# Will this change to a Trainium2 kernel pass its check?

The kernel runs 3 model parts in a row (eva02, sana, gemma270) on the 8 cores of one Trainium2 chip. It is written with Tile and Bass and kept as a source tree under src/, which a build step joins into one file. The check builds it, runs it in the instruction-level simulator with the race detector on, and compares the outputs with a reference. The source before the change passes.

## The change

~~~diff
--- a/src/eva02/layer.py
+++ b/src/eva02/layer.py
@@ -72,7 +72,7 @@
     rope.combine(m, L, "k", 1, 4, act)
     norm_in.turn_weight_parts(m, L, "v", 7, act)
     m.preload("Exp")
-def rest(m, L, cols, rows, with_half, beside_norm):
+def rest(m, L, cols, rows, with_half, beside_norm, at_end):
     clear_old(m, L)
     marks = project.project(m, L)
     project.moments(m, L, marks)
@@ -84,14 +84,16 @@
     L.zh_at, L.zhT_at = {}, {}
     hidden.normalize(m, L, 1)
     ffn.begin_down(m, rows, 2)
-    beside_norm()
+    back = beside_norm()
     warm.keep(m, 6, 3, L.half_at[1])
     hidden.turned(m, L, 1, cols, (4, 5, 6), (m.act, m.dve, m.act))
+    back()
     hidden.normalize(m, L, 0)
     own_turned = lambda half: half == 0 and hidden.turned(m, L, 0, cols, (7, 4, 5), (m.act, m.dve, m.act))
     marks = ffn.down(m, L, 1, 0, own_turned)
     part_at = pair.send_sums(m, "part", L.part_peer, L.part, C.SPANS, marks, 0)
     m.stream.hold("s_q0", part_at)
     marks = ffn.down(m, L, 0, 2)
+    at_end()
     L.y_at = pair.finish(m, L.x1, L.part_peer, part_at, L.y, C.SPANS, marks, 2, with_half)
 
--- a/src/eva02/project.py
+++ b/src/eva02/project.py
@@ -10,7 +10,6 @@
         a, b = half * 512, half * 512 + 512
         dense.begin(m, half, 512, rows.row("eva02_b_o", a, b), (0, m.const["eye"], L.own[:, a:b]))
     beside()
-    warm.keep(m, 6, 6)
 def project(m, L):
     marks = []
     views = [m.stream.use(f"e_o{i}") for i in range(3)]
--- a/src/gemma270/cache.py
+++ b/src/gemma270/cache.py
@@ -1,11 +1,13 @@
 from src.common import turn
 from src.gemma270 import config as C
 GROUPS = [(b, t, min(t + 4, C.TILES)) for b in range(C.SEQS) for t in range(0, C.TILES, 4)]
-def turn_keys(m, L, group, bank, lane):
+def turn_keys(m, L, group, bank):
     b, t0, t1 = GROUPS[group]
     sources = [L.k[:, b, t, f, :] for t in range(t0, t1) for f in range(2)]
     done = turn.blocks(m, bank, sources, [L.kv_at["k", b]])
     src = m.psum.half_words(bank, len(sources) * 128)
     dst = L.k[:, b, t0:t1, :, :].rearrange("p t f e -> p (t f e)")
-    L.keys_at = getattr(L, "keys_at", []) + [turn.out_plain(m, lane, dst, src, bank, done)]
+    def back(lane):
+        L.keys_at = getattr(L, "keys_at", []) + [turn.out_plain(m, lane, dst, src, bank, done)]
+    return back
 
--- a/src/sana/layer.py
+++ b/src/sana/layer.py
@@ -1,26 +1,31 @@
 from src.common import pair, warm
 from src.sana import config as C, ffn, mix, norm_in, project, qkv
-def to_norm(m, L, cols, rows, beside_norm, beside_state):
+def to_shares(m, L, cols, rows, beside_norm):
     L.m1.close(C.EPS)
-    qkv.begin(m, rows)
+    qkv.begin(m, rows, ("k", 2), ("v", 0))
     beside_norm()
-    warm.keep(m, 7, 2, L.m1.joined)
+    warm.keep(m, 3, 4)
     norm_in.turned(m, L, cols)
     m.dve.mark(m.nc.vector.memset(L.part, 0.0))
     qkv.keys(m, L, rows)
     qkv.values(m, L, rows)
     qkv.state(m, L)
-    got = mix.trade(m, L)
-    mix.total(m, L, got)
+    L.shares_at = mix.trade(m, L)
+def from_shares(m, L, cols, rows, beside_state, beside_norm):
+    mix.total(m, L, L.shares_at)
     qkv.queries(m, L, cols)
     beside_state()
-    warm.keep(m, 7, 6)
     project.begin(m, L, rows, 0, 1)
     mix.shares(m, L, lambda: project.begin(m, L, rows, 2))
     ffn.clear_old(m, L)
     project.project(m, L)
-def from_norm(m, L, cols, rows):
+    back = beside_norm()
+    warm.keep(m, 1, 3)
+    project.close(m, L)
+    warm.keep(m, 1, 2, L.m2.joined)
     project.turned(m, L, cols)
+    back()
+    m.stream.hold("s_down1", L.peer_at)
     ffn.up(m, L, cols)
     part_at = pair.send_sums(m, "s_part", L.part_peer, L.sent, C.SPANS, ffn.down(m, L, rows, 1, 4), 4)
     L.y_at = pair.finish(m, L.x1, L.part_peer, part_at, L.y, C.SPANS, ffn.down(m, L, rows, 0, 0), 0)
--- a/src/sana/project.py
+++ b/src/sana/project.py
@@ -1,5 +1,5 @@
 from concourse import mybir
-from src.common import dense, turn, warm
+from src.common import dense, turn
 from src.common.norm import Moments
 from src.sana import config as C
 OP = mybir.AluOpType
@@ -20,9 +20,8 @@
         m.act.wait(L.m2.piece(c, m.psum.bank(bank, C.CHUNK), done))
         L.x1_at.append(m.act.mark(m.nc.scalar.copy(L.x1[:, a:b], m.psum.bank(bank, C.CHUNK))))
         m.bank_free(L.x1_at[-1], bank)
-    warm.keep(m, 1, 4)
+def close(m, L):
     L.m2.close(C.EPS)
-    warm.keep(m, 1, 2, L.m2.joined)
 def turned(m, L, cols):
     m.act.wait(cols.ready)
     m.dve.wait(cols.ready, *L.x1_at)
--- a/src/sana/qkv.py
+++ b/src/sana/qkv.py
@@ -7,8 +7,8 @@
 OPEN = [("k", 0), ("k", 1), ("k", 2), ("v", 0)]
 def term(rows, n, c):
     return rows.row(f"sana_b_{n}", c * C.CHUNK, (c + 1) * C.CHUNK)
-def begin(m, rows):
-    for n, c in OPEN:
+def begin(m, rows, *which):
+    for n, c in which:
         dense.begin(m, BANKS[n] + c, C.CHUNK, term(rows, n, c))
 def chunk(m, L, rows, n, c):
     w = m.stream.use(f"s_{n}{c}")
--- a/src/schedule.py
+++ b/src/schedule.py
@@ -1,5 +1,5 @@
 from concourse import mybir
-from src.common import consts, order
+from src.common import consts, order, warm
 from src.common.arena import Shelf
 from src.common.exchange import Exchange
 from src.common.machine import Machine
@@ -8,7 +8,7 @@
 from src.eva02.plan import Plan as EvaPlan, loads as eva_loads
 from src.gemma270 import cache, layer as gemma, tables as gemma_tables
 from src.gemma270.plan import Plan as GemmaPlan, cols as gemma_cols, load_cache, loads as gemma_loads
-from src.sana import layer as sana, norm_in
+from src.sana import layer as sana, norm_in, qkv as sana_qkv
 from src.sana.plan import Plan as SanaPlan, loads as sana_loads
 EVA_COLS = [("eva02_g_m", 8), ("eva02_b_m", 8), ("eva02_g_hid", 11), ("eva02_b_hid", 11), ("eva02_b_q", 1), ("eva02_b_k", 1), ("eva02_b_v", 1)]
 SANA_COLS = [("sana_g_a", 9), ("sana_b_a", 9), ("sana_g_m", 9), ("sana_b_m", 9), ("sana_b_q", 9), ("sana_b_mup", 12)]
@@ -59,35 +59,39 @@
         load_cache(m, G, "k", E.early_free)
         load_cache(m, G, "v", [], [0])
         m.sp.wait(hello)
-        turn_keys = lambda groups, banks, lane=m.act: [cache.turn_keys(m, G, n, bank, lane) for n, bank in zip(groups, banks)]
-        project.trade(m, E, rows, lambda: turn_keys((0, 1, 2, 3), (2, 3, 4, 5), m.dve))
+        def turn_keys(groups, banks, *lanes):
+            back = [cache.turn_keys(m, G, n, bank) for n, bank in zip(groups, banks)]
+            return lambda: [write(lane) for write, lane in zip(back, lanes)]
+        project.trade(m, E, rows, lambda: turn_keys((0, 1), (2, 3), m.dve, m.act)())
+        scols.turn(4)
+        gcols.turn(5)
         m.sp.wait(E.recv_at)
         m.stream.issue(upto="e_down3")
-        scols.turn(3)
-        gcols.turn(4)
-        eva02.rest(m, E, cols, rows, lambda half, mark: norm_in.moments(m, S, half, mark), lambda: turn_keys([4], [7]))
+        with_half = lambda half, mark: norm_in.moments(m, S, half, mark)
+        at_end = lambda: (sana_qkv.begin(m, rows, ("k", 0), ("k", 1)), warm.keep(m, 6, 3))
+        eva02.rest(m, E, cols, rows, with_half, lambda: turn_keys([2], [7], m.act), at_end)
         load_cache(m, G, "v", [E.own_free], [1])
         m.stream.issue(upto="s_up0")
-    with m.section("sana"):
+    with m.section("sana_shares"):
         m.preload("Gelu_apprx_tanh")
         there = []
         def beside_norm():
             there.append(m.exchange.to_first("y0", y0_all, E.y, E.y_at))
-            turn_keys((5, 6), (6, 7))
-        def beside_state():
-            turn_keys((7, 8, 9), (4, 5, 3), m.dve)
-            gemma_tables.build(m, G, gcols)
-        sana.to_norm(m, S, scols, rows, beside_norm, beside_state)
-        m.stream.issue()
+            turn_keys((3, 4), (6, 7), m.act, m.act)()
+        sana.to_shares(m, S, scols, rows, beside_norm)
     with tc.manual_schedule(engines={mybir.EngineType.SP}):
-        last_sections(m, E, S, G, scols, rows, outs, there, y0_all, y1_all)
-def last_sections(m, E, S, G, scols, rows, outs, there, y0_all, y1_all):
+        last_sections(m, E, S, G, scols, gcols, rows, turn_keys, outs, there, y0_all, y1_all)
+def last_sections(m, E, S, G, scols, gcols, rows, turn_keys, outs, there, y0_all, y1_all):
     nc, wait = m.nc, m.exchange
     with m.section("y0_there"):
         wait.await_at_first(there[0], y0_all)
+        wait.pass_after(wait.sent["shares"], y0_all)
     store(nc, m.pid, outs[0], y0_all, E.y)
-    with m.section("sana_ffn"):
-        sana.from_norm(m, S, scols, rows)
+    with m.section("sana_state"):
+        beside_state = lambda: gemma_tables.build(m, G, gcols)
+        sana.from_shares(m, S, scols, rows, beside_state, lambda: turn_keys([5], [7], m.act))
+        m.stream.issue()
+        turn_keys((6, 7, 8, 9), (3, 7, 4, 5), m.act, m.dve, m.act, m.dve)()
     with m.section("gemma270_scores"):
         m.preload("Exp")
         there.append(wait.to_first("y1", y1_all, S.y, S.y_at))
~~~

## Review

The diff splits qkv.begin in src/sana/qkv.py into named parts and moves ("k", 0) and ("k", 1) into the end of the eva02 section, while OPEN still lists four pairs. Which banks do those pairs take, and does anything else in the file still read OPEN?

~~~text
$ cat -n src/sana/qkv.py | sed -n '1,80p'
1	from concourse import mybir
2	from src.common import dense
3	from src.sana import config as C
4	ACT = mybir.ActivationFunctionType
5	OP = mybir.AluOpType
6	BANKS = {"k": 0, "v": 3}
7	OPEN = [("k", 0), ("k", 1), ("k", 2), ("v", 0)]
8	def term(rows, n, c):
9	    return rows.row(f"sana_b_{n}", c * C.CHUNK, (c + 1) * C.CHUNK)
10	def begin(m, rows):
11	    for n, c in OPEN:
12	        dense.begin(m, BANKS[n] + c, C.CHUNK, term(rows, n, c))
13	def chunk(m, L, rows, n, c):
14	    w = m.stream.use(f"s_{n}{c}")
15	    bias = None if (n, c) in OPEN else term(rows, n, c)
16	    done = dense.group(m, BANKS[n] + c, C.CHUNK, lambda k: L.hT[:, k, :], lambda k: w[:, k, :], range(C.KT), bias, lambda k: L.hT_at[k], first=bias is not None)
17	    m.stream.done(f"s_{n}{c}", done)
18	    return done
19	def keys(m, L, rows):
20	    for c in range(C.CHUNKS):
21	        m.act.wait(chunk(m, L, rows, "k", c))
22	        mark = m.act.mark(m.nc.scalar.activation(L.k[:, c * C.CHUNK : (c + 1) * C.CHUNK], m.psum.bank(c, C.CHUNK), ACT.Relu, bias=m.const["zero"][:, 0:1]))
23	        m.bank_free(mark, c)
24	    L.k_at = mark
25	def values(m, L, rows):
26	    m.dve.mark(m.nc.vector.memset(L.v[:, :, C.HEAD : C.WITH_SUM], 1.0))
27	    for c in range(C.CHUNKS):
28	        m.dve.wait(chunk(m, L, rows, "v", c))
29	        src = m.psum.bank(3 + c, C.CHUNK).rearrange("p (h e) -> p h e", e=C.HEAD)
30	        mark = m.dve.mark(m.nc.vector.tensor_copy(L.v[:, c * 12 : (c + 1) * 12, 0 : C.HEAD], src))
31	        m.bank_free(mark, 3 + c)
32	    L.v_at = mark
33	def state(m, L):
34	    m.pe.wait(L.k_at, L.v_at)
35	    m.bank_wait(6)
36	    for h in range(C.HEADS):
37	        g, j = divmod(h, 4)
38	        out = m.psum.bank(6)[32 * j : 32 * j + 32, g * C.WITH_SUM : (g + 1) * C.WITH_SUM]
39	        inst = m.nc.tensor.matmul(out, L.k[:, h * 32 : h * 32 + 32], L.v[:, h, :], start=True, stop=True)
40	    m.dve.wait(m.pe.mark(inst))
41	    L.part_at = m.dve.mark(m.nc.vector.tensor_copy(L.part[:, 0 : C.STATE], m.psum.bank(6, C.STATE)))
42	    m.bank_free(L.part_at, 6)
43	def queries(m, L, cols):
44	    L.qT_at = []
45	    for c in range(C.CHUNKS):
46	        w = m.stream.use(f"s_q{c}")
47	        done = dense.turned(m, c, lambda k, t: w[:, k, t * 128 : (t + 1) * 128], lambda k: L.hT[:, k, :], range(3), range(C.KT))
48	        m.stream.done(f"s_q{c}", done)
49	        m.act.wait(done, cols.ready)
50	        for t in range(3):
51	            src = m.psum.bank(c)[:, t * 128 : (t + 1) * 128]
52	            mark = m.act.mark(m.nc.scalar.activation(L.qT[:, c * 3 + t, :], src, ACT.Relu, bias=cols.col("sana_b_q", c * 3 + t), scale=1.0))
53	        m.bank_free(mark, c)
54	        L.qT_at.append(mark)
~~~

Keys take banks 0 to 2 and values banks 3 to 5; chunk still skips first for the pairs in OPEN (lines 7, 15 and 16), so ("v", 0) stays begun in bank 3. The diff puts warm.keep(m, 3, 4) after that begin, with beside_norm() between them. Where is keep defined and what bank does each call name, over all of src?

~~~text
$ grep -rnE 'def keep|warm\.keep|def bank_wait|def bank_free|def begin|def group|dense\.begin' src
src/sana/layer.py:7:    warm.keep(m, 7, 2, L.m1.joined)
src/sana/layer.py:17:    warm.keep(m, 7, 6)
src/sana/project.py:7:def begin(m, L, rows, *chunks):
src/sana/project.py:12:        dense.begin(m, BANKS[c], C.CHUNK, rows.row("sana_b_o", a, b), *y)
src/sana/project.py:23:    warm.keep(m, 1, 4)
src/sana/project.py:25:    warm.keep(m, 1, 2, L.m2.joined)
src/sana/qkv.py:10:def begin(m, rows):
src/sana/qkv.py:12:        dense.begin(m, BANKS[n] + c, C.CHUNK, term(rows, n, c))
src/common/warm.py:1:def keep(m, bank, count, *after):
src/common/machine.py:73:    def bank_wait(self, bank):
src/common/machine.py:75:    def bank_free(self, mark, *banks):
src/common/dense.py:1:def group(m, bank, cols, lhs, rhs, tiles, bias=None, ready=lambda k: None, first=True, last=True):
src/common/dense.py:13:def begin(m, bank, cols, *terms):
src/eva02/layer.py:14:def begin(m, L):
src/eva02/layer.py:23:    warm.keep(m, 7, 6, m.const["hot_at"])
src/eva02/layer.py:28:        warm.keep(m, 7, count)
src/eva02/layer.py:88:    warm.keep(m, 6, 3, L.half_at[1])
src/eva02/project.py:11:        dense.begin(m, half, 512, rows.row("eva02_b_o", a, b), (0, m.const["eye"], L.own[:, a:b]))
src/eva02/project.py:13:    warm.keep(m, 6, 6)
src/eva02/ffn.py:9:def begin(m, L, rows, *chunks):
src/eva02/ffn.py:12:            dense.begin(m, bank, C.CHUNK, term(rows, name, c))
src/eva02/ffn.py:13:def begin_down(m, rows, base):
src/eva02/ffn.py:15:        dense.begin(m, base + half, 512, rows.row("eva02_b_down", half * 512, half * 512 + 512))
src/eva02/qkv.py:28:def keep_v(m, L, g, lane):
~~~

The list puts keep at src/common/warm.py line 1. On the changed tree keep names, among others, bank 3 in sana to_shares, bank 1 twice in from_shares and bank 6 in the eva02 end. What does keep write into its bank, with start set or not, and over which columns?

~~~text
$ cat -n src/common/warm.py | sed -n '1,30p'
1	def keep(m, bank, count, *after):
2	    m.pe.wait(*after)
3	    m.bank_wait(bank)
4	    for _ in range(count):
5	        inst = m.nc.tensor.matmul(m.psum.bank(bank), m.const["hot"][:, 0, :], m.const["spare_row"], start=True, stop=True)
6	    m.bank_free(m.pe.mark(inst), bank)
~~~

The grep gave dense.begin at src/common/dense.py line 13 and group at line 1. Question: does begin leave its terms accumulated in the bank with start on the first one, and does group after it start afresh or add to what the bank already holds?

~~~text
$ cat -n src/common/dense.py | sed -n '1,45p'
1	def group(m, bank, cols, lhs, rhs, tiles, bias=None, ready=lambda k: None, first=True, last=True):
2	    t = m.nc.tensor
3	    out = m.psum.bank(bank, cols)
4	    if first:
5	        m.bank_wait(bank)
6	    for i, k in enumerate(tiles):
7	        m.pe.wait(ready(k))
8	        inst = t.matmul(out, lhs(k), rhs(k), start=first and i == 0, stop=last and bias is None and i == len(tiles) - 1, skip_group_check=not first)
9	    if bias is not None:
10	        hot, row = bias
11	        inst = t.matmul(out, hot, row, start=False, stop=last)
12	    return m.pe.mark(inst)
13	def begin(m, bank, cols, *terms):
14	    m.bank_wait(bank)
15	    (hot, row), *others = terms
16	    m.nc.tensor.matmul(m.psum.bank(bank, cols), hot, row, start=True, stop=False, skip_group_check=True)
17	    for at, lhs, rhs in others:
18	        m.nc.tensor.matmul(m.psum.bank(bank)[:, at : at + rhs.shape[1]], lhs, rhs, start=False, stop=False, skip_group_check=True)
19	def turned(m, bank, lhs, rhs, tiles, ks, ready=lambda k: None):
20	    m.bank_wait(bank)
21	    for i, tile in enumerate(tiles):
22	        for j, k in enumerate(ks):
23	            m.pe.wait(ready(k))
24	            w = lhs(k, tile)
25	            out = m.psum.bank(bank)[0 : w.shape[1], i * 128 : (i + 1) * 128]
26	            inst = m.nc.tensor.matmul(out, w, rhs(k), start=j == 0, stop=j == len(ks) - 1)
27	    return m.pe.mark(inst)
~~~

keep writes the whole bank with start=True (warm.py line 5) and group with first=False adds on top (dense.py line 8), so keep in bank 3 would replace the bias of ("v", 0). Those lines do not show what hot and spare_row hold. Where are spare_row, hot and sana_b_v set, and are exchange's sent and pass_after defined?

~~~text
$ grep -rnE 'spare_row|"hot"|sana_b_v|sana_b_|def pass_after|def to_first|def await_at_first|self\.sent|\.sent\[|pass_after|def peer|m2\.joined|peer_at' src
src/main.py:9:    spec |= {"sana_w_mup": (None, "hbm"), "sana_b_mup": ("hbm",), "sana_w_mdown": ("hbm", None)}
src/sana/norm_in.py:14:        m, L.m1, L.y0, L.z, L.hT, pieces, lambda k: cols.col("sana_g_a", k), lambda k: cols.col("sana_b_a", k), [(0, 8)]
src/sana/project.py:12:        dense.begin(m, BANKS[c], C.CHUNK, rows.row("sana_b_o", a, b), *y)
src/sana/project.py:25:    warm.keep(m, 1, 2, L.m2.joined)
src/sana/project.py:30:    L.h2T_at = turn.normalized(m, L.m2, L.x1, L.z, L.hT, pieces, lambda k: cols.col("sana_g_m", k), lambda k: cols.col("sana_b_m", k))
src/sana/project.py:31:    L.peer_at = m.exchange.to_peer("s_hT", L.hT_peer, L.hT, [L.h2T_at[5], L.h2T_at[8]])
src/sana/plan.py:28:        self.sent = w3.put("sent", [128, C.D], BF16)
src/sana/ffn.py:17:            ready = lambda k: L.h2T_at[k] if g == 0 else L.peer_at
src/sana/ffn.py:26:                bias = cols.col("sana_b_mup", k)[rows, :]
src/sana/ffn.py:34:        bias = rows.row("sana_b_mdown", c * C.CHUNK, (c + 1) * C.CHUNK) if g == 0 else None
src/sana/qkv.py:9:    return rows.row(f"sana_b_{n}", c * C.CHUNK, (c + 1) * C.CHUNK)
src/sana/qkv.py:52:            mark = m.act.mark(m.nc.scalar.activation(L.qT[:, c * 3 + t, :], src, ACT.Relu, bias=cols.col("sana_b_q", c * 3 + t), scale=1.0))
src/schedule.py:14:SANA_COLS = [("sana_g_a", 9), ("sana_b_a", 9), ("sana_g_m", 9), ("sana_b_m", 9), ("sana_b_q", 9), ("sana_b_mup", 12)]
src/schedule.py:15:ROWS = [("eva02_b_gate", 0, 0), ("sana_b_o", 0, 1344), ("eva02_b_up", 32, 0), ("sana_b_mdown", 32, 1344)]
src/schedule.py:16:ROWS += [("sana_b_k", 64, 0), ("sana_b_v", 64, 1152), ("eva02_b_o", 96, 0), ("eva02_b_down", 96, 1024)]
src/schedule.py:105:        wait.pass_after(G.all_at, y1_all)
src/common/warm.py:5:        inst = m.nc.tensor.matmul(m.psum.bank(bank), m.const["hot"][:, 0, :], m.const["spare_row"], start=True, stop=True)
src/common/consts.py:20:    c["hot"] = shelf.put("hot", [128, 4, 128], BF16)
src/common/consts.py:21:    c["spare_row"] = c["hot"].rearrange("p a b -> p (a b)")
src/common/consts.py:34:    hot = c["hot"]
src/common/consts.py:59:        return self.m.const["hot"][:, part // 32, :], self.t[:, col + a : col + b]
src/common/exchange.py:18:        self.sent = {}
src/common/exchange.py:33:        self.sent[name] = (here, m.nc.gpsimd.remote_dma_broadcast_local_sem_inc, None)
src/common/exchange.py:46:        self.sent[name] = (here, self.PAIR_ENGINES, None)
src/common/exchange.py:48:    def to_first(self, name, whole, in_, after):
src/common/exchange.py:58:        self.sent[name] = (here, ENGINES, None)
src/common/exchange.py:61:    def await_at_first(self, there, whole):
src/common/exchange.py:67:    def pass_after(self, mark, whole):
src/common/exchange.py:73:        self.m.pool.wait(*self.sent.values(), *arrivals)
src/gemma270/tables.py:5:    dve.wait(cols.ready, m.exchange.sent["mix"])
~~~

spare_row is the hot tile itself, reshaped (consts.py lines 20 and 21); sent is defined at exchange.py line 18 and pass_after at line 67, and sana_b_v lies in row 64 from column 1152, behind sana_b_k (schedule.py line 16). What values fill hot, so what does keep leave in bank 3?

~~~text
$ cat -n src/common/consts.py | sed -n '14,62p'
14	    c["raw"] = shelf.put("raw", [128, 256], FP32)
15	    c["eye32"] = c["raw"][:, 0:128]
16	    c["pair"] = shelf.put("pair", [128, 256], BF16)
17	    c["eye"], c["swap"] = c["pair"][:, 0:128], c["pair"][:, 128:256]
18	    for name, n, dtype in (("ones", 128, BF16), ("ones32", 128, FP32), ("zero", 8, FP32), ("minus_half", 16, FP32), ("spare", 8, FP32), ("eps_share", 1, FP32), ("eps", 1, FP32)):
19	        c[name] = shelf.put(name, [128, n], dtype)
20	    c["hot"] = shelf.put("hot", [128, 4, 128], BF16)
21	    c["spare_row"] = c["hot"].rearrange("p a b -> p (a b)")
22	def load(m, lane):
23	    table = m.nc.inline_tensor(np.concatenate([np.eye(128, dtype=np.float32), swap_matrix()], axis=1), name="eye_swap")
24	    batch = Batch(m.tc, "eye_load")
25	    batch.add(lane, m.const["raw"], table[:, :])
26	    m.preload("Sqrt")
27	    m.const["eye32_at"] = batch.all
28	def build(m):
29	    nc, c = m.nc, m.const
30	    for name, value in (("ones", 1.0), ("ones32", 1.0), ("zero", 0.0), ("minus_half", -0.5), ("eps_share", 256e-6 / 640), ("eps", 1e-6)):
31	        c["ones_at"] = m.pool.mark(nc.gpsimd.memset(c[name], value))
32	    m.pool.wait(c["ones_at"])
33	    m.pool.mark(nc.gpsimd.tensor_tensor(c["spare"][:, 0:1], c["ones32"][:, 0:1], c["minus_half"][:, 0:1], OP.pow))
34	    hot = c["hot"]
35	    m.dve.wait(m.dve.mark(nc.vector.memset(hot, 0.0)))
36	    for i in range(4):
37	        c["hot_at"] = m.dve.mark(nc.vector.memset(hot[32 * i : 32 * i + 1, i, :], 1.0))
38	    m.act.wait(c["eye32_at"])
39	    c["eye_at"] = m.act.mark(nc.scalar.copy(c["pair"], c["raw"]))
40	class Rows:
41	    def __init__(self, m, shelf, width):
42	        self.m = m
43	        self.t = shelf.put("rows", [128, width], BF16)
44	        self.at = {}
45	    def clear(self):
46	        self.zeroed = self.m.pool.mark(self.m.nc.gpsimd.memset(self.t, 0.0))
47	    def load(self, lane, names):
48	        batch = Batch(self.m.tc, "rows")
49	        lane.wait(self.zeroed)
50	        for name, part, col in names:
51	            source = self.m.ins[name]
52	            n = source.shape[0]
53	            batch.add(lane, self.t[part : part + 1, col : col + n], source[:].unsqueeze(0))
54	            self.at[name] = (part, col)
55	        self.loaded = batch.all
56	    def row(self, name, a, b):
57	        part, col = self.at[name]
58	        self.m.pe.wait(self.loaded, self.m.const["hot_at"])
59	        return self.m.const["hot"][:, part // 32, :], self.t[:, col + a : col + b]
60	class Columns:
61	    def __init__(self, m, shelf, group, names):
62	        self.m, self.at, self.group = m, {}, group
~~~

The list gave the entries of sent and pass_after in src/common/exchange.py, and the diff calls pass_after with sent["shares"]. Can that key be missing, does a tuple fit pass_after, and which engine waits there?

~~~text
$ cat -n src/common/exchange.py | sed -n '14,78p'
14	    PAIR_ENGINES = 16
15	    def __init__(self, m):
16	        self.m = m
17	        self.at = 0
18	        self.sent = {}
19	    def box(self, name, shape, dtype):
20	        n = WIDTH[dtype]
21	        for d in shape[1:]:
22	            n *= d
23	        t = self.m.sbuf.place(name, shape, dtype, "mail", self.at)
24	        self.at += -(-n // 32) * 32
25	        return t
26	    def semaphores(self, name):
27	        return self.m.tc.alloc_semaphore(f"{name}_there"), self.m.tc.alloc_semaphore(f"{name}_here")
28	    def spread(self, name, out, in_, after, **pattern):
29	        m = self.m
30	        there, here = self.semaphores(name)
31	        m.pool.wait(*after)
32	        m.nc.gpsimd.remote_dma_broadcast_einops(out, in_, remote_sem=there, local_sem=here, **pattern)
33	        self.sent[name] = (here, m.nc.gpsimd.remote_dma_broadcast_local_sem_inc, None)
34	        return (there, 16, None)
35	    def hello(self, after):
36	        out = self.box("hello", [128, 8, 2], FP32)
37	        return self.spread("hello", out, self.m.const["zero"][:, 0:2], [after], repeat="R p c -> S p R c")
38	    def to_peer(self, name, out, in_, after):
39	        m, g = self.m, self.m.nc.gpsimd
40	        there, here = self.semaphores(name)
41	        m.pool.wait(*after)
42	        for arm in g.switch_core_id(n=ARMS):
43	            peer = get_hbm_peer(arm.pa)
44	            assert peer.peer_dma_mask.bit_count() == self.PAIR_ENGINES
45	            g.remote_dma(out, in_, there, here, peer.peer_pid, peer.peer_routing_id, peer.peer_dma_mask)
46	        self.sent[name] = (here, self.PAIR_ENGINES, None)
47	        return (there, self.PAIR_ENGINES, None)
48	    def to_first(self, name, whole, in_, after):
49	        m, g = self.m, self.m.nc.gpsimd
50	        there, here = self.semaphores(name)
51	        m.pool.wait(*after)
52	        for arm in g.switch_core_id(n=ARMS):
53	            rank = arm.logical % CORES
54	            if rank:
55	                g.remote_dma(whole[rank * 128 : (rank + 1) * 128, :], in_, there, here, *route_to_first(arm.logical))
56	            else:
57	                g.sem_inc(here, ENGINES)
58	        self.sent[name] = (here, ENGINES, None)
59	        m.named.append(whole)
60	        return there
61	    def await_at_first(self, there, whole):
62	        m, s = self.m, self.m.nc.sync
63	        total = (CORES - 1) * ENGINES
64	        s.wait_ge(there, (m.pid == 0) * total)
65	        s.clobber_nop([s.lower_ap(whole)])
66	        m.also[m.sp.mark(s.nop())] = [whole]
67	    def pass_after(self, mark, whole):
68	        m, s = self.m, self.m.nc.sync
69	        m.sp.wait(mark)
70	        s.keepalive_nop([s.lower_ap(whole)])
71	        m.also[m.sp.mark(s.nop())] = [whole]
72	    def settle(self, *arrivals):
73	        self.m.pool.wait(*self.sent.values(), *arrivals)
~~~

Row 0 of hot is 1.0 in its first 128 columns (consts.py lines 35 to 37), so keep in bank 3 leaves 1.0 in columns 0 to 127 and no bias. pass_after accepts a mark on sync, but those lines did not show the key "shares". Who sends "shares", where are stream use, issue and hold defined, and which other banks does sana take?

~~~text
$ grep -rnE '"shares"|def (use|issue|hold|done|state|blocks|normalized|finish|send_sums|close|piece)\(|BANKS|dense\.turned\(|bank_wait\(|turn\.(blocks|normalized)\(|pieces = |to_peer\(|spread\(' src
src/sana/mix.py:6:    return m.exchange.spread("shares", L.shares, L.part, [L.part_at], rearrange="R p (S c) -> S p R c")
src/sana/mix.py:11:    L.state_at = m.exchange.spread("state", L.state, L.total, [m.dve.mark(inst)], repeat="R p c -> S p (R c)")
src/sana/mix.py:18:        m.bank_wait(j)
src/sana/mix.py:33:        turned = turn.blocks(m, bank, [L.mix[:, k * 128 : (k + 1) * 128] for k in range(a, b)], [mark])
src/sana/norm_in.py:12:    pieces = [((0, 1, 2, 3), 4, m.act), ((4, 5, 6, 7), 5, m.dve)]
src/sana/norm_in.py:13:    L.hT_at = turn.normalized(
src/sana/project.py:6:BANKS = (6, 7, 0)
src/sana/project.py:12:        dense.begin(m, BANKS[c], C.CHUNK, rows.row("sana_b_o", a, b), *y)
src/sana/project.py:15:    for c, bank in enumerate(BANKS):
src/sana/project.py:29:    pieces = [((0, 1, 2), 4, m.act), ((3, 4, 5), 5, m.dve), ((6, 7, 8), 6, m.act)]
src/sana/project.py:30:    L.h2T_at = turn.normalized(m, L.m2, L.x1, L.z, L.hT, pieces, lambda k: cols.col("sana_g_m", k), lambda k: cols.col("sana_b_m", k))
src/sana/project.py:31:    L.peer_at = m.exchange.to_peer("s_hT", L.hT_peer, L.hT, [L.h2T_at[5], L.h2T_at[8]])
src/sana/ffn.py:18:            done = dense.turned(m, bank, lambda k, t: w[:, k, t], lambda k: tokens[:, k, :], tiles, range(C.KT), ready)
src/sana/qkv.py:6:BANKS = {"k": 0, "v": 3}
src/sana/qkv.py:12:        dense.begin(m, BANKS[n] + c, C.CHUNK, term(rows, n, c))
src/sana/qkv.py:16:    done = dense.group(m, BANKS[n] + c, C.CHUNK, lambda k: L.hT[:, k, :], lambda k: w[:, k, :], range(C.KT), bias, lambda k: L.hT_at[k], first=bias is not None)
src/sana/qkv.py:33:def state(m, L):
src/sana/qkv.py:35:    m.bank_wait(6)
src/sana/qkv.py:47:        done = dense.turned(m, c, lambda k, t: w[:, k, t * 128 : (t + 1) * 128], lambda k: L.hT[:, k, :], range(3), range(C.KT))
src/common/turn.py:4:def blocks(m, bank, sources, after=()):
src/common/turn.py:6:    m.bank_wait(bank)
src/common/turn.py:30:def normalized(m, moments, x, z, out, pieces, scale, bias, again=()):
src/common/norm.py:15:    def piece(self, i, view, *after):
src/common/norm.py:19:    def close(self, eps):
src/common/warm.py:3:    m.bank_wait(bank)
src/common/stream.py:34:    def use(self, name, part=0):
src/common/stream.py:43:    def done(self, name, mark):
src/common/stream.py:45:    def hold(self, name, *marks):
src/common/stream.py:47:    def issue(self, upto=None):
src/common/order.py:2:def blocks(t):
src/common/machine.py:73:    def bank_wait(self, bank):
src/common/consts.py:87:        m.bank_wait(bank)
src/common/dense.py:5:        m.bank_wait(bank)
src/common/dense.py:14:    m.bank_wait(bank)
src/common/dense.py:20:    m.bank_wait(bank)
src/common/exchange.py:28:    def spread(self, name, out, in_, after, **pattern):
src/common/exchange.py:37:        return self.spread("hello", out, self.m.const["zero"][:, 0:2], [after], repeat="R p c -> S p R c")
src/common/exchange.py:38:    def to_peer(self, name, out, in_, after):
src/common/pair.py:3:def send_sums(m, name, box, tile, spans, marks, base):
src/common/pair.py:11:    return m.exchange.to_peer(name, box, tile, sent)
(96 lines in all)
~~~

The key "shares" is set at sana/mix.py line 6, and the bank 7 blocks do not meet banks 4 to 6 of sana/project.py line 29. src/common/stream.py holds use (line 34), hold (45) and issue (47). Now that the last issue follows from_shares in the diff, can use or hold ahead of it fail or block?

~~~text
$ cat -n src/common/stream.py | sed -n '1,75p'
1	from src.common import arena
2	from src.common.arena import BF16
3	def ktiles(w, a, b, rows=None):
4	    lo, hi = rows or (0, w.shape[0])
5	    return w[lo:hi, a:b].rearrange("(k p) n -> p k n", p=128)
6	class Load:
7	    def __init__(self, name, parts):
8	        self.name, self.parts = name, parts
9	        self.ready = self.freed = self.slot = None
10	        self.after = ()
11	class Stream:
12	    def __init__(self, m):
13	        self.m = m
14	        ring = m.sbuf.place("ring", [128, arena.SLOTS, arena.SLOT_BYTES // 2], BF16, "ring", 0)
15	        self.slots = [ring[:, i, :] for i in range(arena.SLOTS)]
16	        self.sems = [m.tc.alloc_semaphore(f"slot{i}") for i in range(arena.SLOTS)]
17	        self.level = [0] * arena.SLOTS
18	        self.loads, self.issued, self.by_name = [], 0, {}
19	    def plan(self, loads):
20	        for load in loads:
21	            i = len(self.loads)
22	            load.slot = i % arena.SLOTS
23	            self.level[load.slot] += 16 * len(load.parts)
24	            load.ready = (self.sems[load.slot], self.level[load.slot], None)
25	            self.loads.append(load)
26	            self.by_name[load.name] = load
27	    def view(self, load, part):
28	        at, shape, _ = load.parts[part]
29	        n = 1
30	        for d in shape[1:]:
31	            n *= d
32	        flat = self.slots[load.slot][0 : shape[0], at : at + n]
33	        return flat if len(shape) == 2 else flat.rearrange("p (a b) -> p a b", b=shape[2])
34	    def use(self, name, part=0):
35	        load = self.by_name[name]
36	        self.m.pe.wait(load.ready)
37	        return self.view(load, part)
38	    def use_all(self, name, n):
39	        load = self.by_name[name]
40	        self.m.pe.wait(load.ready)
41	        tiles = sum(shape[1] for _, shape, _ in load.parts)
42	        return self.slots[load.slot][:, 0 : tiles * n].rearrange("p (k n) -> p k n", n=n)
43	    def done(self, name, mark):
44	        self.by_name[name].freed = mark
45	    def hold(self, name, *marks):
46	        self.by_name[name].after = marks
47	    def issue(self, upto=None):
48	        lane = self.m.sp
49	        while self.issued < len(self.loads):
50	            i = self.issued
51	            load = self.loads[i]
52	            if i >= arena.SLOTS:
53	                lane.wait(self.loads[i - arena.SLOTS].freed)
54	            lane.wait(*load.after)
55	            for part, (_, _, source) in enumerate(load.parts):
56	                lane.e.dma_start(out=self.view(load, part), in_=source).then_inc(self.sems[load.slot], 16)
57	            self.issued += 1
58	            if load.name == upto:
59	                return
~~~

use queues a wait on PE (stream.py lines 34 to 37) and hold stores marks, so those lines show no Python failure; the sync order behind s_down1 is not shown. The diff begins banks 0 and 1 before pair.finish of eva02. Which banks does pair.py touch or free?

~~~text
$ grep -rnE 'bank|base|marks|m\.pe\.|def |skip_group|joined' src/common/pair.py
3:def send_sums(m, name, box, tile, spans, marks, base):
7:        lane.wait(marks[i])
9:        sent.append(lane.mark(copy(tile[:, a:b], m.psum.bank(base + i, b - a))))
10:        m.bank_free(sent[-1], base + i)
12:def finish(m, x, box, box_at, y, spans, marks, base, with_span=lambda i, mark: None):
17:        m.dve.wait(marks[i])
18:        out.append(m.dve.mark(v.tensor_tensor(y[:, a:b], m.psum.bank(base + i, b - a), x[:, a:b], OP.add)))
19:        m.bank_free(out[-1], base + i)
~~~

pair.finish with base 2 adds banks 2 and 3 to x, writes the sums to y and frees the banks (pair.py lines 18 and 19), so banks 0 and 1 opened by at_end are not its own; norm.py stays unread. keep restarts a begun group in bank 3 with no skip_group_check. Where in the libraries is skip_group_check handled?

~~~text
$ grep -rnE 'skip_group_check|pending_group|group_check|accumulation group|pending zero' lib/concourse
(library or docs, not printed)
~~~

The tolerance is not shown. Bank 3 decides: ("v", 0) is begun there, keep restarts it, and chunk adds without first. Open remain norm.py's banks, the group check in the libraries and the sync order behind s_down1. Does the run give wrong values?

## Verdict

1. The diff begins ("k", 0) and ("k", 1) at the eva02 end, and ("k", 2) and ("v", 0) in to_shares; there warm.keep moves from bank 7 to bank 3.
2. qkv.py lines 6 and 12 put ("v", 0) in bank 3. dense.py lines 14 to 16 write its bias there with start=True, stop=False. bank_wait does not protect it: begin frees and marks nothing.
3. keep (warm.py line 5) then writes the whole of bank 3 with start=True. consts.py lines 21 and 35 to 37 make that product 1.0 in columns 0 to 127 and 0 in the others.
4. OPEN still lists ("v", 0), so chunk passes no bias and first=False (qkv.py lines 15 and 16); group adds onto the ones (dense.py line 8). Values chunk 0 loses sana_b_v and gains 1.0 in 128 columns. These writes are PE matmuls in order, so a race is unlikely. Before, keep took bank 7, outside banks 0 to 3.
5. Closed: finish with base 2 uses banks 2 and 3 (pair.py lines 18 and 19), not 0 and 1; "shares" exists (mix.py line 6, exchange.py line 33).
6. Open: norm.py's banks, sync waits behind s_down1, the libraries' group check and the tolerance. The lost bias weighs most: y1 is likely wrong.

Forecast: wrong values.

## The check

~~~text
tile_stack_eva02_sana_gemma270.py: 43 modules, 2022 lines
Relative error of output 0 in the simulator: 4.547e-03
Relative error of output 1 in the simulator: 8.879e-01
Relative error of output 2 in the simulator: 9.088e-01
E   AssertionError: relative error 8.878843e-01 > 2e-2 in output 1
E   assert 0.8878843252544847 < 0.02
1 failed
~~~

## Finding the cause

The run gave wrong values: outputs 1 and 2 are off by 0.888 and 0.909, output 0 passes. keep in bank 3 is the suspect, and another bank must be free there. Which statements in the changed src/sana/layer.py stand before and after that keep?

~~~text
$ cat -n src/sana/layer.py | sed -n '1,35p'
1	from src.common import pair, warm
2	from src.sana import config as C, ffn, mix, norm_in, project, qkv
3	def to_shares(m, L, cols, rows, beside_norm):
4	    L.m1.close(C.EPS)
5	    qkv.begin(m, rows, ("k", 2), ("v", 0))
6	    beside_norm()
7	    warm.keep(m, 3, 4)
8	    norm_in.turned(m, L, cols)
9	    m.dve.mark(m.nc.vector.memset(L.part, 0.0))
10	    qkv.keys(m, L, rows)
11	    qkv.values(m, L, rows)
12	    qkv.state(m, L)
13	    L.shares_at = mix.trade(m, L)
14	def from_shares(m, L, cols, rows, beside_state, beside_norm):
15	    mix.total(m, L, L.shares_at)
16	    qkv.queries(m, L, cols)
17	    beside_state()
18	    project.begin(m, L, rows, 0, 1)
19	    mix.shares(m, L, lambda: project.begin(m, L, rows, 2))
20	    ffn.clear_old(m, L)
21	    project.project(m, L)
22	    back = beside_norm()
23	    warm.keep(m, 1, 3)
24	    project.close(m, L)
25	    warm.keep(m, 1, 2, L.m2.joined)
26	    project.turned(m, L, cols)
27	    back()
28	    m.stream.hold("s_down1", L.peer_at)
29	    ffn.up(m, L, cols)
30	    part_at = pair.send_sums(m, "s_part", L.part_peer, L.sent, C.SPANS, ffn.down(m, L, rows, 1, 4), 4)
31	    L.y_at = pair.finish(m, L.x1, L.part_peer, part_at, L.y, C.SPANS, ffn.down(m, L, rows, 0, 0), 0)
~~~

keep at line 7 follows the begin of ("v", 0) at line 5 with no use of bank 3 between them, and norm_in.turned follows at line 8. Which bank, if any, does the moments code of src/common/norm.py use, and where does it set joined?

~~~text
$ cat -n src/common/norm.py | sed -n '1,50p'
1	from concourse import mybir
2	from src.common.arena import FP32
3	OP = mybir.AluOpType
4	def rsqrt(m, out, var, eps, after):
5	    g, pool = m.nc.gpsimd, m.pool
6	    pool.wait(after, m.const["ones_at"])
7	    pool.wait(pool.mark(g.tensor_scalar(out, var, eps, None, OP.add)))
8	    return pool.mark(g.tensor_tensor(out, out, m.const["minus_half"][:, 0 : out.shape[1]], OP.pow))
9	class Moments:
10	    def __init__(self, m, shelf, name, pieces):
11	        self.m = m
12	        self.stats = shelf.put(f"{name}_stats", [128, pieces, 6], FP32)
13	        self.mv = shelf.put(f"{name}_mv", [128, 2], FP32)
14	        self.rstd = shelf.put(f"{name}_rstd", [128, 1], FP32)
15	    def piece(self, i, view, *after):
16	        self.m.dve.wait(*after)
17	        self.last = self.m.dve.mark(self.m.nc.vector.bn_stats(self.stats[:, i, :], view))
18	        return self.last
19	    def close(self, eps):
20	        m, v = self.m, self.m.nc.vector
21	        m.dve.wait(self.last)
22	        self.joined = m.dve.mark(v.bn_aggr(self.mv, self.stats.rearrange("p a b -> p (a b)")))
23	        self.ready = rsqrt(m, self.rstd, self.mv[:, 1:2], eps, self.joined)
24	    def rows(self, out, in_):
25	        self.m.dve.wait(self.ready)
26	        return self.m.dve.mark(self.m.nc.vector.tensor_scalar(out, in_, self.mv[:, 0:1], self.rstd, OP.subtract, OP.mult))
~~~

norm.py lines 15 to 26 use no PSUM bank of their own; joined is set at line 22. norm_in.turned works in banks 4 and 5 through turn.normalized (src/sana/norm_in.py lines 12 and 13). Does that function, in src/common/turn.py, wait on a bank before PE writes it and free it afterwards?

~~~text
$ cat -n src/common/turn.py | sed -n '1,50p'
1	from concourse import mybir
2	OP = mybir.AluOpType
3	ACT = mybir.ActivationFunctionType
4	def blocks(m, bank, sources, after=()):
5	    m.pe.wait(m.const["eye_at"], *after)
6	    m.bank_wait(bank)
7	    out = m.psum.half_words(bank)
8	    for i, src in enumerate(sources):
9	        n = src.shape[1]
10	        inst = m.nc.tensor.transpose(out[0:n, i * 128 : i * 128 + src.shape[0]], src, m.const["eye"][0 : src.shape[0], 0 : src.shape[0]])
11	    return m.pe.mark(inst)
12	def out_scaled(m, lane, bank, pieces, after):
13	    lane.wait(after)
14	    marks = []
15	    for at, dst, scale, bias, *rows in pieces:
16	        src = m.psum.half_words(bank)[rows[0] if rows else slice(0, 128), at : at + dst.shape[1]]
17	        if lane is m.act:
18	            inst = m.nc.scalar.activation(dst, src, ACT.Identity, bias=bias, scale=scale)
19	        else:
20	            inst = m.nc.vector.tensor_scalar(dst, src, scale, bias, OP.mult, OP.add)
21	        marks.append(lane.mark(inst))
22	    m.bank_free(marks[-1], bank)
23	    return marks
24	def out_plain(m, lane, dst, src, bank, after):
25	    lane.wait(after)
26	    inst = m.nc.scalar.copy(dst, src) if lane is m.act else m.nc.vector.tensor_copy(dst, src)
27	    mark = lane.mark(inst)
28	    m.bank_free(mark, bank)
29	    return mark
30	def normalized(m, moments, x, z, out, pieces, scale, bias, again=()):
31	    marks, done = {}, []
32	    for ks, _, _ in pieces:
33	        cols = slice(ks[0] * 128, ks[-1] * 128 + 128)
34	        done.append(moments.rows(z[:, cols], x[:, cols]))
35	    for (ks, bank, lane), ready in zip(pieces, done):
36	        turned = blocks(m, bank, [z[:, k * 128 : (k + 1) * 128] for k in ks], [ready])
37	        places = [(i, k) for i, k in enumerate(ks)] + [(ks.index(b), k) for b, k in again if b in ks]
38	        got = out_scaled(m, lane, bank, [(i * 128, out[:, k, :], scale(k), bias(k)) for i, k in places], turned)
39	        marks |= {k: mark for (_, k), mark in zip(places, got)}
40	    return [marks[k] for k in sorted(marks)]
~~~

turn.py at lines 4 to 6 waits on its bank before the blocks, by the earlier grep. Bank 4 is the candidate for the keep. In src/common/machine.py, what does bank_wait at line 73 wait on and what does bank_free at line 75 store, so that keep and turned in one bank stay ordered?

~~~text
$ cat -n src/common/machine.py | sed -n '60,85p'
60	        before = {i.name for i in self.nc.all_instructions()}
61	        with self.tc.tile_critical(name=name, done=done):
62	            self.also, self.named = {}, []
63	            yield self
64	            body = [i for i in self.nc.all_instructions() if i.name not in before]
65	            mine = [*self.sbuf.touched(body), self.psum.t[:], *self.named]
66	            for lane in self.lanes[:4]:
67	                if lane.n:
68	                    done[(lane.sem, lane.n)] = mine
69	            for (sem, value, _), tensors in self.also.items():
70	                done[(sem, value)] = tensors
71	    def preload(self, function):
72	        self.nc.scalar.preload_act_table(getattr(mybir.ActivationFunctionType, function))
73	    def bank_wait(self, bank):
74	        self.pe.wait(self.psum.free[bank])
75	    def bank_free(self, mark, *banks):
76	        for b in banks:
77	            self.psum.free[b] = mark
~~~

Where in src/eva02/hidden.py are banks waited for, freed or passed to turn functions?

~~~text
$ grep -rnE 'bank|turn\.|def |base' src/eva02/hidden.py
5:def join(m, L, g):
19:def normalize(m, L, g):
26:def turned(m, L, g, cols, banks, lanes):
29:    for ks, bank, lane in zip((range(0, 3), range(3, 7), range(7, 11)), banks, lanes):
30:        done = turn.blocks(m, bank, [L.zh[:, g, a:b] for a, b in spans[ks[0] : ks[-1] + 1]], [L.zh_at[g][(spans[ks[-1]][1] - 1) // C.CHUNK]])
35:        for k, mark in zip(ks, turn.out_scaled(m, lane, bank, pieces, done)):
~~~

hidden.turned frees each bank through out_scaled (turn.py line 22), and within a section bank_wait takes the mark that bank_free stored last (machine.py lines 73 to 77), so keep and norm_in.turned may share bank 4 in order. Does moving that one keep bring outputs 1 and 2 back under 2e-2?

The message names output 1, with relative error 0.888 against 0.02; output 2 is 0.909 off, while output 0 is good. In to_shares (src/sana/layer.py) line 5 begins ("v", 0) in bank 3, where qkv.py lines 6 and 12 place it, and dense.begin writes its bias there. Line 7, warm.keep(m, 3, 4), then writes the whole bank with start=True (warm.py line 5). The hot tile is 1.0 in row 0 and columns 0 to 127, so bank 3 holds ones in those columns and zeros beyond. chunk then adds onto that with first=False and no bias, because OPEN lists ("v", 0) (qkv.py lines 7, 15 and 16). Values chunk 0 is wrong. The change from bank 7 to bank 3 in that keep set it off.

~~~diff
--- a/src/sana/layer.py
+++ b/src/sana/layer.py
@@ -4,7 +4,7 @@
     L.m1.close(C.EPS)
     qkv.begin(m, rows, ("k", 2), ("v", 0))
     beside_norm()
-    warm.keep(m, 3, 4)
+    warm.keep(m, 4, 4)
     norm_in.turned(m, L, cols)
     m.dve.mark(m.nc.vector.memset(L.part, 0.0))
     qkv.keys(m, L, rows)
~~~

The check likely passes: bank 3 keeps the bias of ("v", 0) until its group adds to it, and outputs 1 and 2 likely fall under 2e-2. Bank 4 holds no begun group there, and norm_in.turned waits for the mark that keep leaves. The group check in the libraries was not seen.

~~~text
tile_stack_eva02_sana_gemma270.py: 43 modules, 2022 lines
Relative error of output 0 in the simulator: 4.547e-03
Relative error of output 1 in the simulator: 4.138e-03
Relative error of output 2 in the simulator: 5.430e-03
1 passed
~~~

## Why

In the changed src/sana/layer.py, qkv.begin opens ("v", 0) in bank 3 with its bias. After beside_norm(), warm.keep(m, 3, 4) writes that whole bank with start=True (src/common/warm.py line 5), leaving 1.0 in columns 0 to 127 and zeros beyond. OPEN still lists ("v", 0), so chunk adds its products with first=False and no bias. Outputs 1 and 2 were off by 0.888 and 0.909. With only that keep moved to bank 4, the errors were 4.138e-03 and 5.430e-03. The two runs isolate the choice of bank, but not the lost bias from the added ones.

Here the keep between qkv.begin and norm_in.turned failed in a bank holding a begun group, and held in bank 7 before the change and in bank 4 after the fix, where no begun group lay.

Read before the verdict: src/sana/qkv.py:1-80, src/common/warm.py:1-30, src/common/dense.py:1-45, src/common/consts.py:14-62, src/common/exchange.py:14-78, src/common/stream.py:1-75.
